# Will this change to a Trainium2 kernel pass its check?

The kernel runs 3 model parts in a row (gte, moonl, ernie) on the 8 cores of one Trainium2 chip. It is written with Tile and Bass and kept as a source tree under src/, which a build step joins into one file. The check builds it, runs it in the instruction-level simulator with the race detector on, and compares the outputs with a reference. The source before the change passes.

## The change

~~~diff
--- a/src/common/consts.py
+++ b/src/common/consts.py
@@ -9,7 +9,7 @@
 PLAN = stack(
     CONST, CONST_END,
     ("id_f", (P, P), F32), ("id", (P, P), BF), ("ones", (P, P), BF), ("mask_f", (P, P), F32), ("mask", (P, P), BF), ("swap_f", (P, P), F32),
-    ("b_rows", (2, 256), BF), ("qkb", (P, 4), F32), ("pick", (P, 2), F32), ("par_rows", (NROWS, P), BF), ("par", (P, NROWS), F32), ("ecs_rows", (1, 128), BF), ("ecs_rep", (1, 2, 64, 2), BF), ("ecs", (P, 2), F32), ("eps", (P, 2), F32), ("zero", (P, 256), BF),
+    ("b_rows", (2, 256), BF), ("qkb", (P, 4), F32), ("pick", (P, 2), F32), ("par_rows", (NROWS, P), BF), ("par", (P, NROWS), F32), ("ecs_rows", (1, 128), BF), ("ecs_rep", (1, 2, 64, 2), BF), ("ecs", (P, 2), F32), ("eps", (P, 2), F32), ("zero", (P, 16), BF), ("hello", (16, 8, 16), BF),
 )
 def tables(nc):
     r, i = np.divmod(np.arange(P), 16)
--- a/src/common/exchange.py
+++ b/src/common/exchange.py
@@ -6,6 +6,8 @@
 GOT = 16
 def to_all(k, dst, src, arrived, kind, pattern, **sizes):
     k.nc.gpsimd.remote_dma_broadcast_einops(dst, src, remote_sem=arrived, local_sem=k.s.sent, sizes=sizes or None, **{kind: pattern})
+def hello(k):
+    to_all(k, k.c.hello[:], k.c.zero[0:16, 0:16], k.s.hi, "repeat", "R p f -> S p R f")
 def to_partner(k, dst, src, arrived):
     for arm in k.nc.gpsimd.switch_core_id(n=ARMS):
         peer = get_hbm_peer(arm.pa)
--- a/src/common/sems.py
+++ b/src/common/sems.py
@@ -9,7 +9,7 @@
     "rod", "rop", "mt8", "mtp", "mtc", "lt", "la", "lx", "lz", "ltt", "rk", "rq", "qx", "lp", "kn", "ke", "qo", "ko", "rx", "y1", "y3",
     "kp", "kev_a", "kev_d", "eq", "er", "erp", "es", "em", "emp", "ew", "ev", "en", "eo", "ex", "eg", "eh", "ed", "ef", "ey",
     "rwp", "rw",
-    "xa", "xx1", "xp1", "l0", "xk", "xl", "xn", "xr", "xm", "xx2", "xp2", "l1", "xy", "xo", "xh", "x2A", "xf", "sent",
+    "hi", "xa", "xx1", "xp1", "l0", "xk", "xl", "xn", "xr", "xm", "xx2", "xp2", "l1", "xy", "xo", "xh", "x2A", "xf", "sent",
     "done0", "done1", "done2",
 )
 def make(tc):
--- /dev/null
+++ b/src/common/warm.py
@@ -0,0 +1,5 @@
+from src.common.isa import spread
+def keep(k, n, bank):
+    for _ in range(n):
+        k.nc.tensor.matmul(k.bank.f32(bank, 512).rearrange("p (x n) -> p x n", x=4), k.c.ones[:], spread(k.c.ones[:], 1, 4), start=True, stop=True)
+
--- a/src/ernie/keys.py
+++ b/src/ernie/keys.py
@@ -16,7 +16,7 @@
     s = k.s
     engine, copy, sem = (k.nc.scalar, k.nc.scalar.copy, s.kev_a) if g % 2 else (k.nc.vector, k.nc.vector.tensor_copy, s.kev_d)
     if g < 2:
-        engine.wait_ge(s.sent, 10 * SENT)
+        engine.wait_ge(s.sent, 11 * SENT)
     engine.wait_ge(s.kp, g + 1)
     first = GROUPS[g][0]
     copy(k.e.kT[:, first : first + len(GROUPS[g])].rearrange("p t n -> p (t n)"), bank(k, g)).then_inc(sem, 1)
--- a/src/gte/qkv.py
+++ b/src/gte/qkv.py
@@ -20,6 +20,7 @@
         elif b == 1:
             pe.wait_ge(s.xt_a, 2)
             pe.wait_ge(s.xt_d, 3)
+            pe.wait_ge(s.tab, 2)
         else:
             pe.wait_ge(s.wh, 8)
         cols = bass.ds(mine * 320, 320) if b == 2 else slice(320 * b, 320 * b + 320)
@@ -30,7 +31,6 @@
             last.then_inc(s.qk, 1)
     landed(k, pe, "wv")
     landed(k, pe, "bv")
-    pe.wait_ge(s.tab, 2)
     for i, (_, tiles) in enumerate(VBANKS):
         if i == 2:
             pe.wait_ge(s.raw, 1)
--- a/src/gte/turn.py
+++ b/src/gte/turn.py
@@ -1,6 +1,8 @@
 from src.common.isa import ALU, spread
 from src.common.stream import landed
+from src.common import warm
 from src.gte.loads import ORDER
+WARM = (2, 2, 2, 2, 4)
 def place(engine_copy, dst, src, tile):
     for part in range(2):
         col = (128 * tile - 128 + 64 * part) % 640
@@ -8,9 +10,9 @@
         last = engine_copy(out, src[:, :, 64 * part : 64 * part + 64].rearrange("p t (j r) -> p t r j", r=8))
     return last
 def x_bank(k, n):
-    return k.bank.bf(n % 2, 768).rearrange("p (t n) -> p t n", t=6)
+    return k.bank.all[:, 1024 * (n % 2) : 1024 * (n % 2) + 1024].rearrange("p (b n) -> p b n", b=2)[:, :, 0:384].rearrange("p b (t n) -> p b t n", t=3)
 def table_bank(k, j):
-    return k.bank.bf(2 + j, 640)
+    return k.bank.bf(6 + j, 640)
 def pe(k):
     pe, g, s = k.nc.tensor, k.g, k.s
     pe.wait_ge(s.boot, 17)
@@ -19,8 +21,9 @@
         if n >= 2:
             pe.wait_ge(s.xt_a if n % 2 else s.xt_d, n // 2)
         for t in range(6):
-            last = pe.transpose(x_bank(k, n)[:, t, :], g.x[:, tile, t::6], k.c.id[:])
+            last = pe.matmul(x_bank(k, n)[:, t // 3, t % 3, :], g.x[:, tile, t::6], k.c.id[:], start=True, stop=True)
         last.then_inc(s.xp, 1)
+        warm.keep(k, WARM[n], 5)
     pe.wait_ge(s.par_in, 64)
     for part in range(2):
         last = pe.transpose(k.bank.bf(4, 2, at=2 * part), k.c.b_rows[:, 128 * part : 128 * part + 128], k.c.id[:2, :2])
@@ -39,7 +42,9 @@
     last.then_inc(s.own, 1)
 def evacuate(k, engine_copy, engine, n, sem):
     engine.wait_ge(k.s.xp, n + 1)
-    place(engine_copy, k.g.xT[:], x_bank(k, n), ORDER[n]).then_inc(sem, 1)
+    for b in range(2):
+        last = place(engine_copy, k.g.xT[:, 3 * b : 3 * b + 3], x_bank(k, n)[:, b], ORDER[n])
+    last.then_inc(sem, 1)
 def table(k, engine_copy, engine, j, dst):
     engine.wait_ge(k.s.csp, j + 2)
     for tile in range(5):
--- a/src/moonl/attn.py
+++ b/src/moonl/attn.py
@@ -41,7 +41,7 @@
     attention.pe(k, a)
 def pool(k):
     m = k.m
-    k.nc.gpsimd.wait_ge(k.s.sent, 8 * SENT)
+    k.nc.gpsimd.wait_ge(k.s.sent, 9 * SENT)
     k.nc.gpsimd.wait_ge(k.s.nm, 5)
     exchange.to_all(k, m.mixR[:], m.mix[:], k.s.xm, "rearrange", "R (S i) b n -> S (b i) R n", i=16)
 
--- a/src/moonl/proj.py
+++ b/src/moonl/proj.py
@@ -65,7 +65,7 @@
     rotate(dve, s.rq, 0, (m.qr[:, 0], m.qr[:, 1]), halves[:, :, 0], halves[:, :, 1], cos, sin, [m.mt[:, j] for j in range(4)])
 def pool(k):
     pool, m, s = k.nc.gpsimd, k.m, k.s
-    pool.wait_ge(s.sent, 3 * SENT)
+    pool.wait_ge(s.sent, 4 * SENT)
     pool.wait_ge(s.lx, 1)
     exchange.to_all(k, m.krA[64:96], m.krT[64:96, :], s.xk, "repeat", "R p f -> S p R f")
     pool.wait_ge(s.lz, 1)
--- a/src/schedule.py
+++ b/src/schedule.py
@@ -1,5 +1,6 @@
 from types import SimpleNamespace
 from src.common import arena, attention, consts, params, sems, stream
+from src.common import exchange, warm
 from src.common.exchange import FIRST_GOT, SENT
 from src.ernie import attn as e_attn
 from src.ernie import keys as e_keys
@@ -56,12 +57,13 @@
     consts.pool_loads(k)
     g_turn.pool(k)
     g_qkv.pool(k)
+    exchange.hello(k)
     attention.pool(k, k.ga)
     g_attn.pool(k)
     g_oproj.pool(k)
-    m_inp.pool(k)
     for t in range(8):
         m_reorder.pool(k, t)
+    m_inp.pool(k)
     g_mlp.pool(k)
     m_proj.pool(k)
     m_lift.pool(k)
@@ -74,9 +76,11 @@
     e_oproj.pool(k)
     m_rows.pool(k)
     e_mlp.pool(k)
-    nc.gpsimd.wait_ge(s.sent, 17 * SENT)
+    nc.gpsimd.wait_ge(s.sent, 18 * SENT)
 def pe(k):
     k.pid_pe = k.nc.tensor.partition_id()
+    k.nc.tensor.wait_ge(k.s.ones, 1)
+    warm.keep(k, 4, 7)
     g_turn.pe(k)
     g_qkv.pe(k)
     g_attn.pe(k, k.ga)
~~~

## Review

The diff shrinks the tile zero from 256 to 16 columns, adds the tile hello and moves PE's wait for s.tab. Who writes zero and ones in src/common/consts.py, in which order, and which semaphores are raised?

~~~text
$ cat -n src/common/consts.py | sed -n '1,80p'
1	import numpy as np
2	from src.common.arena import CONST, CONST_END, stack
3	from src.common.isa import BF, F32, P
4	BIG = -float(2**100)
5	ROWS = {"gte_g_a": (0, 6), "gte_b_a": (6, 6), "gte_g_m": (12, 6), "gte_b_m": (18, 6), "moonl_g_a": (24, 8), "moonl_g_m": (32, 8),
6	        "moonl_g_c": (40, 2), "ernie_g_a": (42, 8), "ernie_g_m": (50, 8)}
7	NROWS = 58
8	PARAMS = 13
9	PLAN = stack(
10	    CONST, CONST_END,
11	    ("id_f", (P, P), F32), ("id", (P, P), BF), ("ones", (P, P), BF), ("mask_f", (P, P), F32), ("mask", (P, P), BF), ("swap_f", (P, P), F32),
12	    ("b_rows", (2, 256), BF), ("qkb", (P, 4), F32), ("pick", (P, 2), F32), ("par_rows", (NROWS, P), BF), ("par", (P, NROWS), F32), ("ecs_rows", (1, 128), BF), ("ecs_rep", (1, 2, 64, 2), BF), ("ecs", (P, 2), F32), ("eps", (P, 2), F32), ("zero", (P, 256), BF),
13	)
14	def tables(nc):
15	    r, i = np.divmod(np.arange(P), 16)
16	    token = 8 * i + r
17	    mask = np.where(token[:, None] >= token[None, :], 0.0, BIG).astype(np.float32)
18	    swap = np.zeros((P, P), np.float32)
19	    even = np.arange(0, P, 2)
20	    swap[even + 1, even] = -1.0
21	    swap[even, even + 1] = 1.0
22	    return {"id_f": nc.inline_tensor(np.eye(P, dtype=np.float32), "id_tab"), "mask_f": nc.inline_tensor(mask, "mask_tab"),
23	            "swap_f": nc.inline_tensor(swap, "swap_tab")}
24	def col(k, name):
25	    row, n = ROWS[name]
26	    return k.c.par[:, row : row + n]
27	def act_loads(k):
28	    nc, c, ins, s = k.nc, k.c, k.ins, k.s
29	    nc.scalar.dma_start(c.id_f[:], k.tables["id_f"][:, :]).then_inc(s.boot, 16)
30	    nc.scalar.wait_ge(s.ones, 1)
31	    for j, n in enumerate("qk"):
32	        rows = c.b_rows[j : j + 1, :].rearrange("o (b x h d) -> o b x h d", b=2, x=2, h=2)
33	        bias = ins[f"gte_b_{n}"][:].unsqueeze(0).rearrange("o (h x d) -> o x h d", h=3, x=2)
34	        nc.scalar.dma_start(rows[:, 0], bias[:, :, 0:2]).then_inc(s.par_in, 16)
35	        nc.scalar.dma_start(rows[:, 1, :, 0], bias[:, :, 2]).then_inc(s.par_in, 16)
36	def pool_loads(k):
37	    c, ins, s = k.c, k.ins, k.s
38	    moves = [(c.par_rows[row : row + n, :], ins[name][:].rearrange("(t p) -> t p", p=P)) for name, (row, n) in ROWS.items()]
39	    moves += [(c.ecs_rows[:, 64 * j : 64 * j + 64], ins[f"ernie_{n}"][:, :]) for j, n in enumerate(("cos", "sin"))]
40	    moves += [(getattr(c, n)[:], k.tables[n][:, :]) for n in ("mask_f", "swap_f")]
41	    for dst, src in moves:
42	        k.nc.gpsimd.dma_start(dst, src).then_inc(s.prm, 16)
43	    assert len(moves) == PARAMS
44	def pool(k):
45	    nc, c, s = k.nc, k.c, k.s
46	    nc.gpsimd.memset(c.b_rows[:], 0.0)
47	    nc.gpsimd.memset(c.zero[:], 0.0)
48	    nc.gpsimd.memset(c.eps[:, 0:1], 1e-5)
49	    nc.gpsimd.memset(c.eps[:, 1:2], 1e-6)
50	    nc.gpsimd.memset(c.ones[:], 1.0).then_inc(s.ones, 1)
~~~

Zero and ones are memset on Pool in consts.py lines 47 and 50, with s.ones raised once by line 50; act_loads waits for it. Which lines in src read zero, wait for s.ones, s.tab, s.own, s.sent, s.hi, s.xp and s.csp?

~~~text
$ grep -rnE 'c\.zero|s\.ones|s\.tab\b|s\.sent|s\.hi\b|s\.own\b|s\.csp|s\.xp\b' src
src/gte/turn.py:23:        last.then_inc(s.xp, 1)
src/gte/turn.py:27:    last.then_inc(s.csp, 1)
src/gte/turn.py:32:        last.then_inc(s.csp, 1)
src/gte/turn.py:39:    last.then_inc(s.own, 1)
src/gte/turn.py:41:    engine.wait_ge(k.s.xp, n + 1)
src/gte/turn.py:44:    engine.wait_ge(k.s.csp, j + 2)
src/gte/turn.py:47:    last.then_inc(k.s.tab, 1)
src/gte/turn.py:57:    nc.vector.wait_ge(s.csp, 1)
src/gte/turn.py:67:    k.nc.scalar.wait_ge(k.s.own, 1)
src/gte/turn.py:68:    k.nc.scalar.copy(k.g.xoT[:].rearrange("p t n -> p (t n)"), k.bank.bf(1, 480)).then_inc(k.s.own, 1)
src/gte/attn.py:39:    k.nc.tensor.wait_ge(k.s.ones, 2)
src/gte/qkv.py:33:    pe.wait_ge(s.tab, 2)
src/gte/qkv.py:50:    act.wait_ge(s.ones, 2)
src/gte/qkv.py:67:    dve.wait_ge(s.tab, 2)
src/gte/qkv.py:84:    pool.memset(g.v[:, :, :, 64:65], 1.0).then_inc(s.ones, 1)
src/gte/oproj.py:37:    dve.wait_ge(s.own, 2)
src/ernie/mlp.py:41:    k.nc.gpsimd.memset(k.e.x2A[:, 1:8, :], 0.0).then_inc(k.s.ones, 1)
src/ernie/mlp.py:42:    k.nc.gpsimd.memset(k.e.parts[:, 1:8, :], 0.0).then_inc(k.s.ones, 1)
src/ernie/mlp.py:43:    k.nc.gpsimd.wait_ge(k.s.ones, 5)
src/ernie/keys.py:19:        engine.wait_ge(s.sent, 10 * SENT)
src/moonl/proj.py:68:    pool.wait_ge(s.sent, 3 * SENT)
src/moonl/attn.py:40:    pe.wait_ge(s.ones, 3)
src/moonl/attn.py:44:    k.nc.gpsimd.wait_ge(k.s.sent, 8 * SENT)
src/moonl/lift.py:39:    pool.memset(m.mv[:, :, :, 64:65], 1.0).then_inc(s.ones, 1)
src/moonl/lift.py:40:    pool.wait_ge(s.ones, 3)
src/schedule.py:31:    items = g_loads.own(k) + m_loads.queries(k)
src/schedule.py:77:    nc.gpsimd.wait_ge(s.sent, 17 * SENT)
src/common/consts.py:30:    nc.scalar.wait_ge(s.ones, 1)
src/common/consts.py:47:    nc.gpsimd.memset(c.zero[:], 0.0)
src/common/consts.py:50:    nc.gpsimd.memset(c.ones[:], 1.0).then_inc(s.ones, 1)
src/common/exchange.py:8:    k.nc.gpsimd.remote_dma_broadcast_einops(dst, src, remote_sem=arrived, local_sem=k.s.sent, sizes=sizes or None, **{kind: pattern})
src/common/exchange.py:12:        k.nc.gpsimd.remote_dma(dst, src, remote_sem=arrived, local_sem=k.s.sent, pid=peer.peer_pid, routing_id=peer.peer_routing_id,
src/common/exchange.py:23:            k.nc.gpsimd.remote_dma(slots[r], src, remote_sem=arrived, local_sem=k.s.sent, pid=first.pnc, routing_id=first.rid, dma_engine_mask=mask)
src/common/exchange.py:26:            k.nc.gpsimd.sem_inc(k.s.sent, SENT - FIRST_BITS.get(r, 0))
~~~

The diff changes PE code in src/gte/turn.py, src/schedule.py and src/gte/qkv.py; in the last the wait for s.tab moves from before the V banks to b == 1. What does this file write to which banks, who evacuates them, and what waits protect the banks?

~~~text
$ cat -n src/gte/qkv.py | sed -n '1,80p'
1	from concourse import bass
2	from src.common.isa import ACT, ALU, spread
3	from src.common.stream import landed
4	BANKS = ((4, 5), (6, 7), (0, 1))
5	VBANKS = ((2, (0, 1)), (3, (2, 3)), (4, (4,)))
6	def block_bank(k, b, part):
7	    return k.bank.f32(BANKS[b][part], 320)
8	def v_bank(k, i):
9	    bank, tiles = VBANKS[i]
10	    return k.bank.f32(bank, 192 * len(tiles)).rearrange("p (t n) -> p t n", n=192)
11	def pe(k):
12	    pe, g, s = k.nc.tensor, k.g, k.s
13	    mine = k.pid_pe % 2
14	    for b in range(3):
15	        if b == 0:
16	            pe.wait_ge(s.xt_d, 2)
17	            pe.wait_ge(s.xt_a, 1)
18	            pe.wait_ge(s.wh, 4)
19	            pe.wait_ge(s.par, 1)
20	        elif b == 1:
21	            pe.wait_ge(s.xt_a, 2)
22	            pe.wait_ge(s.xt_d, 3)
23	        else:
24	            pe.wait_ge(s.wh, 8)
25	        cols = bass.ds(mine * 320, 320) if b == 2 else slice(320 * b, 320 * b + 320)
26	        w = g.wqh if b == 2 else g.wkh
27	        for part in range(2):
28	            for t in range(6):
29	                last = pe.matmul(block_bank(k, b, part), w[:, t, part, :], g.xT[:, t, cols], start=t == 0, stop=t == 5)
30	            last.then_inc(s.qk, 1)
31	    landed(k, pe, "wv")
32	    landed(k, pe, "bv")
33	    pe.wait_ge(s.tab, 2)
34	    for i, (_, tiles) in enumerate(VBANKS):
35	        if i == 2:
36	            pe.wait_ge(s.raw, 1)
37	        for j, tile in enumerate(tiles):
38	            pe.matmul(v_bank(k, i)[:, j], k.c.ones[0:1, :], g.bv[:], start=True, stop=False)
39	            for t in range(6):
40	                last = pe.matmul(v_bank(k, i)[:, j], g.xT[:, t, tile * 128 : tile * 128 + 128], g.wv[:, t, :], start=False, stop=t == 5)
41	        last.then_inc(s.vp, 1)
42	def act(k):
43	    act, g, s = k.nc.scalar, k.g, k.s
44	    act.wait_ge(s.par, 1)
45	    for b in range(3):
46	        for part in range(2):
47	            act.wait_ge(s.qk, 2 * b + part + 1)
48	            j = 2 * part + (b < 2)
49	            act.activation(g.raw[:, b, part, :], block_bank(k, b, part), ACT.Identity, bias=k.c.qkb[:, j : j + 1]).then_inc(s.raw, 1)
50	    act.wait_ge(s.ones, 2)
51	    for i, (_, tiles) in enumerate(VBANKS):
52	        act.wait_ge(s.vp, i + 1)
53	        act.copy(g.v[:, tiles[0] : tiles[-1] + 1, :, 0:64], v_bank(k, i).rearrange("p t (h d) -> p t h d", h=3)).then_inc(s.vv, 1)
54	def rotate(k, b, out, cols):
55	    dve, g, s = k.nc.vector, k.g, k.s
56	    both = lambda ap: spread(ap, 1, 2)
57	    dve.wait_ge(s.rp, 4 * b)
58	    dve.wait_ge(s.raw, 2 * b + 2)
59	    x = g.raw[:, b]
60	    dve.tensor_tensor(g.t[:, 1][0:64], x[64:128], both(g.sinT[64:128, cols]), op=ALU.mult).then_inc(s.rp, 1)
61	    dve.tensor_tensor(g.t[:, 1][64:128], x[0:64], both(g.sinT[0:64, cols]), op=ALU.mult).then_inc(s.rp, 1)
62	    dve.tensor_tensor(g.t[:, 0], x, both(g.cosT[:, cols]), op=ALU.mult).then_inc(s.rp, 1)
63	    dve.wait_ge(s.rp, 4 * b + 3)
64	    dve.tensor_tensor(out, g.t[:, 0], g.t[:, 1], op=ALU.add).then_inc(s.rp, 1)
65	def dve(k):
66	    dve, g, s = k.nc.vector, k.g, k.s
67	    dve.wait_ge(s.tab, 2)
68	    for b in range(2):
69	        cols = slice(320 * b, 320 * b + 320)
70	        rotate(k, b, g.kk[:, :, cols], cols)
71	    rotate(k, 2, g.q[:], bass.ds(k.pid_dve % 2 * 320, 320))
72	    dve.wait_ge(s.rp, 12)
73	    for j, (out, cols) in enumerate(((slice(0, 320), slice(0, 320)), (slice(320, 384), slice(256, 320)), (slice(384, 640), slice(0, 256)))):
74	        dve.tensor_scalar(g.qm[:, out], g.q[:, 0, cols], k.c.pick[:, min(j, 1) : min(j, 1) + 1], None, op0=ALU.mult).then_inc(s.rp, 1)
75	def pool(k):
76	    pool, g, s = k.nc.gpsimd, k.g, k.s
77	    for dst, src, name in ((g.wkh, g.wk, "wk"), (g.wqh, g.wq, "wq")):
78	        rows = dst[:].rearrange("p t b (x h d) -> p t b x h d", x=2, h=2)
79	        cols = src[:].rearrange("p t (h x d) -> p t h x d", h=3, x=2)
80	        landed(k, pool, name)
~~~

The lines in qkv.py 4 to 5 place the K and Q blocks in banks 4 to 7, 0 and 1, and V in banks 2, 3 and 4; the wait for s.tab 2 at line 33 moves before banks 6 and 7. What do turn.py's tables, own tile and x banks occupy and in what order do ACT, DVE and PE read and write them?

~~~text
$ cat -n src/gte/turn.py | sed -n '1,75p'
1	from src.common.isa import ALU, spread
2	from src.common.stream import landed
3	from src.gte.loads import ORDER
4	def place(engine_copy, dst, src, tile):
5	    for part in range(2):
6	        col = (128 * tile - 128 + 64 * part) % 640
7	        out = dst[:, :, col : col + 64].rearrange("p t (r j) -> p t r j", r=8)
8	        last = engine_copy(out, src[:, :, 64 * part : 64 * part + 64].rearrange("p t (j r) -> p t r j", r=8))
9	    return last
10	def x_bank(k, n):
11	    return k.bank.bf(n % 2, 768).rearrange("p (t n) -> p t n", t=6)
12	def table_bank(k, j):
13	    return k.bank.bf(2 + j, 640)
14	def pe(k):
15	    pe, g, s = k.nc.tensor, k.g, k.s
16	    pe.wait_ge(s.boot, 17)
17	    for n, tile in enumerate(ORDER):
18	        landed(k, pe, f"x{tile}")
19	        if n >= 2:
20	            pe.wait_ge(s.xt_a if n % 2 else s.xt_d, n // 2)
21	        for t in range(6):
22	            last = pe.transpose(x_bank(k, n)[:, t, :], g.x[:, tile, t::6], k.c.id[:])
23	        last.then_inc(s.xp, 1)
24	    pe.wait_ge(s.par_in, 64)
25	    for part in range(2):
26	        last = pe.transpose(k.bank.bf(4, 2, at=2 * part), k.c.b_rows[:, 128 * part : 128 * part + 128], k.c.id[:2, :2])
27	    last.then_inc(s.csp, 1)
28	    pe.wait_ge(s.cs4, 3)
29	    for j in range(2):
30	        for tile in range(5):
31	            last = pe.transpose(table_bank(k, j)[:, 128 * tile : 128 * tile + 128], g.cs4[:, tile, j, :], k.c.id[:])
32	        last.then_inc(s.csp, 1)
33	def pe_own(k):
34	    pe, g, s = k.nc.tensor, k.g, k.s
35	    landed(k, pe, "xo")
36	    pe.wait_ge(s.dg, 8)
37	    for t in range(6):
38	        last = pe.transpose(k.bank.bf(1, 480)[:, 80 * t : 80 * t + 80], g.xo[:, t * 128 : t * 128 + 128], k.c.id[:80, :80])
39	    last.then_inc(s.own, 1)
40	def evacuate(k, engine_copy, engine, n, sem):
41	    engine.wait_ge(k.s.xp, n + 1)
42	    place(engine_copy, k.g.xT[:], x_bank(k, n), ORDER[n]).then_inc(sem, 1)
43	def table(k, engine_copy, engine, j, dst):
44	    engine.wait_ge(k.s.csp, j + 2)
45	    for tile in range(5):
46	        last = place(engine_copy, dst[:].unsqueeze(1), table_bank(k, j)[:, 128 * tile : 128 * tile + 128].unsqueeze(1), tile)
47	    last.then_inc(k.s.tab, 1)
48	def dve(k):
49	    nc, c, s = k.nc, k.c, k.s
50	    nc.vector.wait_ge(s.boot, 16)
51	    nc.vector.tensor_copy(c.id[:], c.id_f[:]).then_inc(s.boot, 1)
52	    for j in range(2):
53	        for q in range(4):
54	            nc.vector.memset(c.pick[32 * q : 32 * q + 32, j : j + 1], float(q % 2 == j))
55	    for n in (0, 2):
56	        evacuate(k, nc.vector.tensor_copy, nc.vector, n, s.xt_d)
57	    nc.vector.wait_ge(s.csp, 1)
58	    nc.vector.tensor_copy(c.qkb[:], k.bank.bf(4, 4)).then_inc(s.par, 1)
59	    evacuate(k, nc.vector.tensor_copy, nc.vector, 4, s.xt_d)
60	    table(k, nc.vector.tensor_copy, nc.vector, 0, k.g.cosT)
61	def act(k):
62	    nc, s = k.nc, k.s
63	    for n in (1, 3):
64	        evacuate(k, nc.scalar.copy, nc.scalar, n, s.xt_a)
65	    table(k, nc.scalar.copy, nc.scalar, 1, k.g.sinT)
66	def act_own(k):
67	    k.nc.scalar.wait_ge(k.s.own, 1)
68	    k.nc.scalar.copy(k.g.xoT[:].rearrange("p t n -> p (t n)"), k.bank.bf(1, 480)).then_inc(k.s.own, 1)
69	def pool(k):
70	    nc, g, s = k.nc, k.g, k.s
71	    rows = lambda j: g.cs4[:, :, j].rearrange("p t (h d) -> p t h d", h=4)
72	    landed(k, nc.gpsimd, "cos")
73	    nc.gpsimd.tensor_copy(rows(0), spread(g.cs[:, 0], 2, 4)).then_inc(s.cs4, 1)
74	    landed(k, nc.gpsimd, "sin")
75	    nc.gpsimd.tensor_copy(rows(1)[:, :, 0:2], spread(g.cs[:, 1], 2, 2)).then_inc(s.cs4, 1)
~~~

In src/schedule.py the diff adds the call of hello and one call of warm.keep, and moves m_inp.pool after the reorder loop; the other warm.keep call is in turn.py. Which calls stand on SP and Pool, and in which order?

~~~text
$ cat -n src/schedule.py | sed -n '1,80p'
1	from types import SimpleNamespace
2	from src.common import arena, attention, consts, params, sems, stream
3	from src.common.exchange import FIRST_GOT, SENT
4	from src.ernie import attn as e_attn
5	from src.ernie import keys as e_keys
6	from src.ernie import loads as e_loads
7	from src.ernie import mlp as e_mlp
8	from src.ernie import oproj as e_oproj
9	from src.ernie import plan as e_plan
10	from src.ernie import qkv as e_qkv
11	from src.gte import attn as g_attn
12	from src.gte import loads as g_loads
13	from src.gte import mlp as g_mlp
14	from src.gte import oproj as g_oproj
15	from src.gte import plan as g_plan
16	from src.gte import qkv as g_qkv
17	from src.gte import rows as g_rows
18	from src.gte import turn as g_turn
19	from src.moonl import attn as m_attn
20	from src.moonl import inp as m_inp
21	from src.moonl import lift as m_lift
22	from src.moonl import loads as m_loads
23	from src.moonl import mlp as m_mlp
24	from src.moonl import oproj as m_oproj
25	from src.moonl import plan as m_plan
26	from src.moonl import proj as m_proj
27	from src.moonl import reorder as m_reorder
28	from src.moonl import rows as m_rows
29	def loads(k):
30	    s, gate = k.s, stream.gate
31	    items = g_loads.own(k) + m_loads.queries(k)
32	    items += [gate(s.nm, 3)] + g_loads.up_w(k)
33	    items += [gate(s.no, 1)] + g_loads.down_w(k) + m_loads.latent(k) + m_loads.out_w(k)[:4]
34	    items += [gate(s.pt, 1), gate(s.up, 4)] + m_loads.out_w(k)[4:] + m_loads.gate_w(k)
35	    items += [gate(s.rq, 6), gate(s.qx, 1)] + m_loads.up_w(k)[:5]
36	    items += [gate(s.nm, 5)] + m_loads.up_w(k)[5:]
37	    items += [gate(s.no, 5)] + m_loads.down_w(k) + e_loads.keys(k)
38	    items += [gate(s.pt, 2)] + e_loads.proj(k) + e_loads.values(k) + e_loads.out_w(k) + e_loads.mlp_w(k)
39	    return items
40	def sp(k):
41	    nc, s = k.nc, k.s
42	    first = g_loads.inputs(k) + g_loads.out_w(k) + g_loads.gate_w(k)
43	    stream.issue(k, first, window=sems.RING)
44	    k.pid = nc.sync.partition_id()
45	    rest = loads(k)
46	    k.at = stream.places(first + rest)
47	    stream.issue(k, rest, len(first))
48	    for arrived, n, done in ((s.l0, 2, s.done0), (s.l1, 4, s.done1)):
49	        nc.sync.wait_ge(s.rw, n)
50	        nc.sync.wait_ge(arrived, FIRST_GOT)
51	        nc.sync.nop().then_inc(done, 1)
52	def pool(k):
53	    nc, s = k.nc, k.s
54	    consts.pool(k)
55	    g_qkv.pool_zeros(k)
56	    consts.pool_loads(k)
57	    g_turn.pool(k)
58	    g_qkv.pool(k)
59	    attention.pool(k, k.ga)
60	    g_attn.pool(k)
61	    g_oproj.pool(k)
62	    m_inp.pool(k)
63	    for t in range(8):
64	        m_reorder.pool(k, t)
65	    g_mlp.pool(k)
66	    m_proj.pool(k)
67	    m_lift.pool(k)
68	    g_rows.pool(k)
69	    attention.pool(k, k.ma)
70	    e_mlp.clear(k)
71	    m_attn.pool(k)
72	    m_oproj.pool(k)
73	    m_mlp.pool(k)
74	    e_oproj.pool(k)
75	    m_rows.pool(k)
76	    e_mlp.pool(k)
77	    nc.gpsimd.wait_ge(s.sent, 17 * SENT)
78	def pe(k):
79	    k.pid_pe = k.nc.tensor.partition_id()
80	    g_turn.pe(k)
~~~

The diff adds hello to src/common/exchange.py, ahead of the other sends, and raises four totals of s.sent by one. Which sends raise s.sent, and by how much?

~~~text
$ cat -n src/common/exchange.py | sed -n '1,50p'
1	from concourse.replica_groups import PhysicalAddress, get_dma_mask_from_physical, get_hbm_peer, logical_to_physical_core_id
2	ARMS = 128
3	SENT = 16
4	FIRST_BITS = {1: 16, 2: 16, 3: 16, 4: 8, 5: 8, 6: 8, 7: 8}
5	FIRST_GOT = sum(FIRST_BITS.values())
6	GOT = 16
7	def to_all(k, dst, src, arrived, kind, pattern, **sizes):
8	    k.nc.gpsimd.remote_dma_broadcast_einops(dst, src, remote_sem=arrived, local_sem=k.s.sent, sizes=sizes or None, **{kind: pattern})
9	def to_partner(k, dst, src, arrived):
10	    for arm in k.nc.gpsimd.switch_core_id(n=ARMS):
11	        peer = get_hbm_peer(arm.pa)
12	        k.nc.gpsimd.remote_dma(dst, src, remote_sem=arrived, local_sem=k.s.sent, pid=peer.peer_pid, routing_id=peer.peer_routing_id,
13	                               dma_engine_mask=peer.peer_dma_mask)
14	def route_to_first(arm):
15	    first = PhysicalAddress.from_phys(logical_to_physical_core_id(arm.logical - arm.logical % 8))
16	    return first, get_dma_mask_from_physical(arm.pa.phys, first.phys)
17	def to_first(k, slots, src, arrived):
18	    for arm in k.nc.gpsimd.switch_core_id(n=ARMS):
19	        r = arm.logical % 8
20	        if r:
21	            first, mask = route_to_first(arm)
22	            assert mask.bit_count() == FIRST_BITS[r], (arm.logical, mask)
23	            k.nc.gpsimd.remote_dma(slots[r], src, remote_sem=arrived, local_sem=k.s.sent, pid=first.pnc, routing_id=first.rid, dma_engine_mask=mask)
24	            k.nc.gpsimd.sem_inc(arrived, FIRST_GOT)
25	        if r == 0 or FIRST_BITS[r] < SENT:
26	            k.nc.gpsimd.sem_inc(k.s.sent, SENT - FIRST_BITS.get(r, 0))
~~~

exchange.py adds SENT per local send; turn.py lines 43 to 47 raise s.tab after reading table banks. Open hazards: zero read by hello after a Pool memset, banks 6 and 7 freed by s.tab, moved m_inp. What does qkv.py's pool run ahead of hello, from line 75 on, and does it wait for the memset of zero?

~~~text
$ cat -n src/gte/qkv.py | sed -n '75,100p'
75	def pool(k):
76	    pool, g, s = k.nc.gpsimd, k.g, k.s
77	    for dst, src, name in ((g.wkh, g.wk, "wk"), (g.wqh, g.wq, "wq")):
78	        rows = dst[:].rearrange("p t b (x h d) -> p t b x h d", x=2, h=2)
79	        cols = src[:].rearrange("p t (h x d) -> p t h x d", h=3, x=2)
80	        landed(k, pool, name)
81	        for x in range(2):
82	            pool.tensor_copy(rows[:, :, 0, x], cols[:, :, 0:2, x]).then_inc(s.wh, 1)
83	            pool.tensor_copy(rows[:, :, 1, x, 0], cols[:, :, 2, x]).then_inc(s.wh, 1)
84	    pool.memset(g.v[:, :, :, 64:65], 1.0).then_inc(s.ones, 1)
85	def pool_zeros(k):
86	    g = k.g
87	    for w in (g.wkh, g.wqh):
88	        k.nc.gpsimd.memset(w[:].rearrange("p t b (x h d) -> p t b x h d", x=2, h=2)[:, :, 1, :, 1], 0.0)
89	    k.nc.gpsimd.memset(g.diag[:, 7, :], 0.0)
~~~

The schedule lines to 80 showed the Pool order but not PE, ACT and DVE in full. In src/schedule.py from line 78 on, in what order do turn, own, qkv and attention stand on each engine?

~~~text
$ cat -n src/schedule.py | sed -n '78,157p'
78	def pe(k):
79	    k.pid_pe = k.nc.tensor.partition_id()
80	    g_turn.pe(k)
81	    g_qkv.pe(k)
82	    g_attn.pe(k, k.ga)
83	    g_turn.pe_own(k)
84	    params.pe(k)
85	    g_oproj.pe(k)
86	    g_mlp.pe(k)
87	    m_inp.pe(k)
88	    m_proj.pe(k)
89	    g_rows.pe(k)
90	    m_lift.pe(k)
91	    m_attn.pe(k, k.ma)
92	    m_oproj.pe(k)
93	    m_mlp.pe(k, lambda g: [e_keys.pe(k, n) for n in range(3 * g, 3 * g + 3)])
94	    e_qkv.pe(k)
95	    e_attn.pe(k)
96	    m_rows.pe(k)
97	    e_oproj.pe(k)
98	    e_mlp.pe(k)
99	    e_mlp.finish_pe(k)
100	def act(k):
101	    consts.act_loads(k)
102	    k.nc.scalar.preload_act_table_set("natural_log_exp_and_others")
103	    g_turn.act(k)
104	    g_qkv.act(k)
105	    attention.act(k, k.ga)
106	    g_turn.act_own(k)
107	    g_oproj.act(k)
108	    g_mlp.act(k)
109	    m_inp.act(k)
110	    m_proj.act(k)
111	    m_lift.act(k)
112	    attention.act(k, k.ma)
113	    m_oproj.act(k)
114	    m_mlp.act(k, lambda g: [e_keys.take(k, n) for n in range(3 * g, 3 * g + 3) if n % 2])
115	    e_qkv.act(k)
116	    e_attn.act(k)
117	    e_oproj.act(k)
118	    e_mlp.act(k)
119	def dve(k):
120	    k.pid_dve = k.nc.vector.partition_id()
121	    g_turn.dve(k)
122	    g_qkv.dve(k)
123	    attention.dve(k, k.ga)
124	    params.dve(k)
125	    g_oproj.dve(k)
126	    g_mlp.dve(k, lambda g: [m_reorder.dve(k, t) for t in (2 * g, 2 * g + 1)])
127	    m_inp.dve(k)
128	    m_proj.dve(k)
129	    g_rows.dve(k)
130	    m_lift.dve(k)
131	    attention.dve(k, k.ma)
132	    m_oproj.dve(k)
133	    m_mlp.dve(k, lambda g: [e_keys.take(k, n) for n in range(3 * g, 3 * g + 3) if n % 2 == 0])
134	    e_qkv.dve(k)
135	    e_attn.dve(k)
136	    m_rows.dve(k)
137	    e_oproj.dve(k)
138	    e_mlp.dve(k)
139	    e_mlp.finish_dve(k)
140	def run(tc, ins, outs):
141	    nc = tc.nc
142	    k = SimpleNamespace(tc=tc, nc=nc, ins=ins, outs=outs, s=sems.make(tc), bank=arena.Banks(nc), tables=consts.tables(nc))
143	    k.c, k.g, k.m, k.e = (arena.place(nc, p) for p in (consts.PLAN, g_plan.PLAN, m_plan.PLAN, e_plan.PLAN))
144	    k.ga, k.ma = g_attn.describe(k), m_attn.describe(k)
145	    with tc.tile_critical(name="layers"):
146	        for program in (sp, pool, pe, act, dve):
147	            program(k)
148	    out = outs[0][:, :].rearrange("(j r) d -> j r d", r=8)
149	    with tc.If(k.pid == 0):
150	        nc.sync.dma_start(out[16:80], k.g.land0[0:64])
151	        nc.sync.dma_start(out[0:16], k.g.land0[64:80])
152	        nc.sync.dma_start(outs[1][:, :].rearrange("(i r) d -> i r d", r=8), k.m.land1[:])
153	    nc.scalar.dma_start(outs[2][:, :], k.e.erows[:])
~~~

The schedule change puts m_inp.pool after the eight m_reorder.pool calls. Which semaphores do the functions in src/moonl/inp.py wait for and raise?

~~~text
$ grep -rnE . src/moonl/inp.py
1:from src.common.consts import col
2:from src.common.isa import ALU, cast, spread
3:from src.common.norms import rms_act, rms_dve, rms_pe
4:from src.common.stream import landed
5:TILES = [0, 1, 2, 3, 4, 5, 0, 1]
6:def x(k, first, last):
7:    return k.g.y0T[:, TILES[first] : TILES[last] + 1, 0:64]
8:def act(k):
9:    m = k.m
10:    k.nc.scalar.wait_ge(k.s.no, 3)
11:    rms_act(k, 2, 0, x(k, 0, 5), m.msq[:], m.mrs[:], k.bank.f32(0, 64), 8, k.c.eps[:, 1:2])
12:def pe(k):
13:    pe, m, s = k.nc.tensor, k.m, k.s
14:    pe.wait_ge(s.mt8, 1)
15:    pt = k.bank.bf(5, 128)
16:    for j in range(2):
17:        last = pe.transpose(pt[:, 64 * j : 64 * j + 64], m.tab8[:, j].rearrange("p r d -> p (r d)"), k.c.id[:64, :64])
18:    last.then_inc(s.mtp, 1)
19:    rms_pe(k, 2, 0, m.msq[:], k.bank.f32(0, 64), TILES)
20:def dve(k):
21:    dve, m, s = k.nc.vector, k.m, k.s
22:    gain = col(k, "moonl_g_a")
23:    dve.wait_ge(s.no, 3)
24:    dve.tensor_tensor(m.mxg[:, 0:6], x(k, 0, 5), cast(gain[:, 0:6], 64), op=ALU.mult)
25:    dve.tensor_tensor(m.mxg[:, 6:8], x(k, 6, 7), cast(gain[:, 6:8], 64), op=ALU.mult).then_inc(s.ng, 1)
26:    dve.wait_ge(s.mtp, 1)
27:    dve.tensor_copy(m.csT[:].rearrange("p j n -> p (j n)"), k.bank.bf(5, 128)).then_inc(s.mtc, 1)
28:    rms_dve(k, 2, 0, m.mxg[:], m.mrs[:], m.h[:])
29:def pool(k):
30:    pool, m, s = k.nc.gpsimd, k.m, k.s
31:    landed(k, pool, "mtab")
32:    pool.tensor_copy(m.tab8[:], spread(m.tab[:], 2, 8)).then_inc(s.mt8, 1)
~~~

What does src/moonl/reorder.py read, write, wait for and raise on Pool, and does it depend on something that the moved m_inp.pool produces?

~~~text
$ grep -rnE . src/moonl/reorder.py
1:from src.common.stream import landed
2:def source(k, t):
3:    return k.m.wq9[:, t + 1].rearrange("p j n -> p (j n)").rearrange("p (h r e) -> p h r e", h=2, r=8)
4:def dve(k, t):
5:    dve, m, s = k.nc.vector, k.m, k.s
6:    if t == 0:
7:        landed(k, dve, "mwq")
8:    else:
9:        dve.wait_ge(s.rop, 2 * t)
10:        dve.wait_ge(s.rod, t)
11:    out = m.wq9[:, t, 0:8].rearrange("p r (h e) -> p h r e", h=2)
12:    dve.tensor_copy(out, source(k, t)[:, :, :, 0:64]).then_inc(s.rod, 1)
13:def pool(k, t):
14:    pool, m, s = k.nc.gpsimd, k.m, k.s
15:    if t == 0:
16:        landed(k, pool, "mwq")
17:    else:
18:        pool.wait_ge(s.rod, t)
19:        pool.wait_ge(s.rop, 2 * t)
20:    for h in range(2):
21:        out = m.wq9[:, t, 8 + 2 * h : 10 + 2 * h].rearrange("p x (r d) -> p x r d", r=8)
22:        pool.tensor_copy(out, source(k, t)[:, h, :, 64:96].rearrange("p r (x d) -> p x r d", x=2)).then_inc(s.rop, 1)
~~~

On Pool, reorder.py waits for DVE's s.rod and inp.py raises s.mt8, which PE meets only after g_mlp; neither reads the other's tiles. qkv.py 75 to 84 waits for landed loads, not s.ones. What do docs say on whether a DMA issued by an engine is ordered after that engine's earlier compute writes?

~~~text
$ grep -rnE '([Ss]ame.engine|own engine|in.order|pipelin|drain|program order).*(DMA|dma|write|complet|read|semaphore|race|order)|(DMA|dma).*(race|same engine|same-engine|own engine|program order|drain)' docs
(library or docs, not printed)
~~~

Does the rest of g_turn.pool, from turn.py line 76, wait for anything that orders the memset of zero before hello?

~~~text
$ cat -n src/gte/turn.py | sed -n '69,100p'
69	def pool(k):
70	    nc, g, s = k.nc, k.g, k.s
71	    rows = lambda j: g.cs4[:, :, j].rearrange("p t (h d) -> p t h d", h=4)
72	    landed(k, nc.gpsimd, "cos")
73	    nc.gpsimd.tensor_copy(rows(0), spread(g.cs[:, 0], 2, 4)).then_inc(s.cs4, 1)
74	    landed(k, nc.gpsimd, "sin")
75	    nc.gpsimd.tensor_copy(rows(1)[:, :, 0:2], spread(g.cs[:, 1], 2, 2)).then_inc(s.cs4, 1)
76	    nc.gpsimd.tensor_scalar(rows(1)[:, :, 2:4], spread(g.cs[:, 1], 2, 2), -1.0, None, op0=ALU.mult).then_inc(s.cs4, 1)
~~~

The lines of g_turn.pool hold landed waits for cos and sin and no wait for s.ones; with qkv.py 75 to 84 none of the read Pool lines orders the memset of zero before hello. Does the check report a data race on zero, or does something unread order it?

## Verdict

1. Banks 6 and 7: the tables move there. The s.tab 2 wait stands before block b == 1, which writes 6 and 7. turn.py 43 to 47 raises s.tab after the reads, and ACT and DVE run turn before qkv. Closed, no cycle.
2. The x tiles become float in banks 0 to 3. Block 2 (banks 0, 1) and V (banks 2, 3) follow xt_a 2 and xt_d 3, and s.xt_* is raised after both halves. Closed. Warm writes to 5 and 7 are PE's own, before the blocks and tables.
3. s.sent: hello adds one send ahead of the four waits that grep listed, and each rises by one. Closed for counts.
4. m_inp.pool after reorder: reorder.py needs DVE's s.rod; PE waits for s.mt8 in m_inp.pe, after g_mlp.pe. No cycle seen in these lines. Load slots for mtab, the sizes in sems.py and arena.py: not read, open.
5. hello reads zero by remote DMA from Pool. Before, grep showed no reader of c.zero. The writer is the memset at consts.py 47; s.ones is raised at line 50. Pool lines up to hello (consts.py 36 to 50, turn.py 69 to 76, qkv.py 75 to 89) never wait for s.ones. Elsewhere lift.py 39 to 40 waits on its own s.ones. This weighs most: nothing read orders the DMA read after the memset, so a data race on zero is likely.

Forecast: data race.

## The check

~~~text
tile_stack_gte_moonl_ernie.py: 43 modules, 1633 lines
E   concourse.bass_interp.WorkerRaceCondition: Worker process crashed during simulation: 1 (exit code 1), 2 (exit code 1), 3 (exit code 1), 4 (exit code 1), 5 (exit code 1), 6 (exit code 1), 7 (exit code 1), 8 (exit code 1)
E   Worker 1 raised bass_rust.RaceCondition: Single-core race (core 0)
E   READ(timed_kernel/zero_109) without proper synchronization with prior op WRITE(timed_kernel/zero_109) which is Pool instruction #6, but this READ is only synchronized with Pool instructions through #4.
E   Prior Instruction I-582 :  PL Memset out=[dt.bfloat16@timed_kernel/zero_109_set:[[16, 128], [1, 16]]] mode=Const constant=0  layer=timed_kernel
E   Current Instruction I-618 :  PL RemoteDMABroadcastHostgenTriggerAnt out=[dt.bfloat16@timed_kernel/hello_110_set:[[128, 16], [1, 128]]] in=[dt.bfloat16@timed_kernel/zero_109_set:[[16, 16], [1, 16]]] contiguous_bytes=32 remote_sem=189 remote_sem_name=hi local_sem_update=SyncUpdate(sync_type='semaphore', id=207, ant_name='sent', update_mode='sem-add-imm', update_value=16, update_reg=None) src_stride_d=0 src_stride_i=262144 src_stride_j=0 dst_stride_s=32 dst_stride_i=262144 dst_stride_j=0 dim_i=16 dim_j=1 dst_shared=False cce=0 cce_dtype=0 replica_group_size=8 port_peer_only=False  layer=timed_kernel
E   Prior WRITE AP: PhysicalAccessPattern(ap=[[16, 128], [1, 16]], offset=0, dtype=dt.bfloat16, dynamic_ap_info=None, memref='timed_kernel/zero_109', memsetref='timed_kernel/zero_109_set', shape_register=None, bass_ap=None)
E   Current READ AP: PhysicalAccessPattern(ap=[[16, 16], [1, 16]], offset=0, dtype=dt.bfloat16, dynamic_ap_info=None, memref='timed_kernel/zero_109', memsetref='timed_kernel/zero_109_set', shape_register=None, bass_ap=None)
E   Shadow view of prior WRITE:5
E   Shadow view of current READ:202
E   Prior Instruction Traceback:
E     File "test_sim_stack_gte_moonl_ernie.py", line 1161, in test_tile_stack_gte_moonl_ernie
E       _rtest()
E     File "test_sim_stack_gte_moonl_ernie.py", line 867, in test_tile_stack_gte_moonl_ernie
E       _ret = tile_stack_gte_moonl_ernie_kernel(tc, ins, outs)
E     File "src/main.py:6, in tile_stack_gte_moonl_ernie_kernel
E       schedule__run(tc, ins, outs)
E     File "src/schedule.py:151, in schedule__run
E       program(k)
E     File "src/schedule.py:55, in schedule__pool
E       common_consts__pool(k)
E     File "src/common/consts.py:47, in common_consts__pool
E       nc.gpsimd.memset(c.zero[:], 0.0)
E   Current Instruction Traceback:
E     File "test_sim_stack_gte_moonl_ernie.py", line 1161, in test_tile_stack_gte_moonl_ernie
E       _rtest()
E     File "test_sim_stack_gte_moonl_ernie.py", line 867, in test_tile_stack_gte_moonl_ernie
E       _ret = tile_stack_gte_moonl_ernie_kernel(tc, ins, outs)
E     File "src/main.py:6, in tile_stack_gte_moonl_ernie_kernel
E       schedule__run(tc, ins, outs)
E     File "src/schedule.py:151, in schedule__run
E       program(k)
E     File "src/schedule.py:60, in schedule__pool
E       common_exchange__hello(k)
E     File "src/common/exchange.py:10, in common_exchange__hello
E       common_exchange__to_all(k, k.c.hello[:], k.c.zero[0:16, 0:16], k.s.hi, "repeat", "R p f -> S p R f")
E     File "src/common/exchange.py:8, in common_exchange__to_all
E       k.nc.gpsimd.remote_dma_broadcast_einops(dst, src, remote_sem=arrived, local_sem=k.s.sent, sizes=sizes or None, **{kind: pattern})
E     File "concourse/bass.py", line 830, in remote_dma_broadcast_einops
E   caused by RuntimeError: in instruction I-618: OpDebugInfo(OpDebugInfoData { op_name: None, tensorizer_id: None, filename: Some("tile_stack_gte_moonl_ernie.py"), lineno: Some(11), bass_funcname: Some("common_exchange__to_all"), kernel_name: Some("test_tile_stack_gte_moonl_ernie:timed_kernel"), 
E   (The other workers' errors are in this exception's `raised`, and on stderr.)
1 failed
~~~

## Finding the cause

The check reports a race on zero: the memset at consts.py 47 is Pool instruction 6, and the read in hello is synchronized only through 4. The move of m_inp.pool stayed open. How does src/common/stream.py make landed wait, and does a later load reuse a semaphore that m_inp.pool now reads later?

~~~text
$ cat -n src/common/stream.py | sed -n '1,70p'
1	from src.common.sems import RING
2	WINDOW = 4
3	def load(name, dst, src):
4	    return (name, dst, src)
5	def gate(sem, count):
6	    return (None, sem, count)
7	def places(items):
8	    at = {}
9	    for i, (name, _, _) in enumerate(x for x in items if x[0]):
10	        at.setdefault(name, []).append(i)
11	    return at
12	def issue(k, items, i=0, window=WINDOW):
13	    sp, ring = k.nc.sync, k.s.ring
14	    for name, a, b in items:
15	        if name is None:
16	            sp.wait_ge(a, b)
17	            continue
18	        for j in (i - RING, i - window):
19	            if j >= 0 and (j == i - window or window < RING):
20	                sp.wait_ge(ring[j % RING], 16 * (j // RING + 1))
21	        sp.dma_start(a, b).then_inc(ring[i % RING], 16)
22	        i += 1
23	def landed(k, engine, name):
24	    for i in k.at[name][-RING:]:
25	        engine.wait_ge(k.s.ring[i % RING], 16 * (i // RING + 1))
26	def rows(name, dst, src, tiles, step):
27	    view = src[:, :].rearrange("(t p) n -> p t n", p=128)
28	    return [load(name, dst[:, t : min(t + step, tiles)], view[:, t : min(t + step, tiles)]) for t in range(0, tiles, step)]
~~~

Which loads are named mtab and mwq in src?

~~~text
$ grep -rnE 'mtab|mwq|RING|"ones"|s\.mt8|\.tab8|m\.tab\b' src
src/moonl/proj.py:55:    rotate(dve, s.rk, 0, (m.kr[:, 0:16], m.kr[:, 16:32]), pk[:, 0:16], pk[:, 16:32], m.tab[:, 0, :], m.tab[:, 1, :], [m.kt[:, j] for j in range(4)])
src/moonl/reorder.py:7:        landed(k, dve, "mwq")
src/moonl/reorder.py:16:        landed(k, pool, "mwq")
src/moonl/loads.py:5:    return [load("mwq", k.m.wq9[:, t + 1].rearrange("p j n -> p (j n)"), view[:, t]) for t in range(8)]
src/moonl/loads.py:12:        out.append(load("mtab", m.tab[:, j, :], ins[f"moonl_{name}"][:, :].rearrange("(i r) d -> r i d", r=8)[bass.ds(k.pid, 1)].squeeze(0)))
src/moonl/inp.py:14:    pe.wait_ge(s.mt8, 1)
src/moonl/inp.py:17:        last = pe.transpose(pt[:, 64 * j : 64 * j + 64], m.tab8[:, j].rearrange("p r d -> p (r d)"), k.c.id[:64, :64])
src/moonl/inp.py:31:    landed(k, pool, "mtab")
src/moonl/inp.py:32:    pool.tensor_copy(m.tab8[:], spread(m.tab[:], 2, 8)).then_inc(s.mt8, 1)
src/schedule.py:44:    stream.issue(k, first, window=sems.RING)
src/common/stream.py:1:from src.common.sems import RING
src/common/stream.py:18:        for j in (i - RING, i - window):
src/common/stream.py:19:            if j >= 0 and (j == i - window or window < RING):
src/common/stream.py:20:                sp.wait_ge(ring[j % RING], 16 * (j // RING + 1))
src/common/stream.py:21:        sp.dma_start(a, b).then_inc(ring[i % RING], 16)
src/common/stream.py:24:    for i in k.at[name][-RING:]:
src/common/stream.py:25:        engine.wait_ge(k.s.ring[i % RING], 16 * (i // RING + 1))
src/common/consts.py:11:    ("id_f", (P, P), F32), ("id", (P, P), BF), ("ones", (P, P), BF), ("mask_f", (P, P), F32), ("mask", (P, P), BF), ("swap_f", (P, P), F32),
src/common/sems.py:2:RING = 12
src/common/sems.py:4:    "boot", "prm", "par_in", "par", "cs4", "wh", "xp", "xt_d", "xt_a", "csp", "tab", "own", "ones", "pcp", "pcd",
src/common/sems.py:17:    s.ring = [tc.alloc_semaphore(f"ring{i}") for i in range(RING)]
~~~

stream.py 18 to 25 shows a load counter that rises in rounds, with SP waiting for older rounds before reuse, so a later wait for mtab still finds its count. The missing order of zero should be cured here; does the kernel pass once hello waits for s.ones?

The message names a write of zero, Pool instruction 6 (the memset at consts.py 47), and a read of zero by the remote DMA in hello (exchange.py), synchronized with Pool only through instruction 4. The change added hello after g_qkv.pool in schedule.py, the first reader of zero. The Pool lines between them (turn.py 72 and 74, qkv.py 80) wait for landed loads, and none waits for s.ones. Pool raises s.ones after the memset, at consts.py 50, and again at qkv.py 84, both ahead of hello; the next raise, lift.py 39, stands after hello on Pool. A wait for count 2 in hello therefore orders the memset before the DMA reads it.

~~~diff
--- a/src/common/exchange.py
+++ b/src/common/exchange.py
@@ -7,6 +7,7 @@
 def to_all(k, dst, src, arrived, kind, pattern, **sizes):
     k.nc.gpsimd.remote_dma_broadcast_einops(dst, src, remote_sem=arrived, local_sem=k.s.sent, sizes=sizes or None, **{kind: pattern})
 def hello(k):
+    k.nc.gpsimd.wait_ge(k.s.ones, 2)
     to_all(k, k.c.hello[:], k.c.zero[0:16, 0:16], k.s.hi, "repeat", "R p f -> S p R f")
 def to_partner(k, dst, src, arrived):
     for arm in k.nc.gpsimd.switch_core_id(n=ARMS):
~~~

The race on zero should disappear, because both raises of s.ones precede the wait on Pool. The kernel likely passes; the placement in arena.py and the moved m_inp.pool are the parts not fully closed.

~~~text
tile_stack_gte_moonl_ernie.py: 43 modules, 1634 lines
E   concourse.bass_interp.WorkerRaceCondition: Worker process crashed during simulation: 1 (exit code 1), 2 (exit code 1), 3 (exit code 1), 4 (exit code 1), 5 (exit code 1), 6 (exit code 1), 7 (exit code 1), 8 (exit code 1)
E   Worker 1 raised bass_rust.SemaphoreRace: Pool (I-6711) clears semaphore 189:hi from 16 to 0 but is not ordered after these increments of it, which may then land after it:
E     core 0 (I-619) (incremented it to 2)
E     core 3 (I-619) (incremented it to 4)
E     core 2 (I-619) (incremented it to 6)
E     core 6 (I-619) (incremented it to 8)
E     core 1 (I-619) (incremented it to 10)
E     core 5 (I-619) (incremented it to 12)
E     core 4 (I-619) (incremented it to 14)
E     core 7 (I-619) (incremented it to 16)
E   (The other workers' errors are in this exception's `raised`, and on stderr.)
1 failed
~~~

The race on zero is gone; the check now reports that Pool clears hi while the eight increments of it are not ordered before the clear. Who waits for hi and for the other arrival semaphores, and with which count?

~~~text
$ grep -rnE 's\.hi\b|\bGOT\b|s\.sent, 18' src
src/gte/mlp.py:3:from src.common.exchange import GOT
src/gte/mlp.py:15:    pe.wait_ge(s.xx1, GOT)
src/gte/mlp.py:39:    dve.wait_ge(s.xp1, GOT)
src/gte/oproj.py:3:from src.common.exchange import GOT
src/gte/oproj.py:13:    pe.wait_ge(s.xa, GOT)
src/ernie/mlp.py:2:from src.common.exchange import FIRST_GOT, GOT
src/ernie/mlp.py:11:    pe.wait_ge(s.xh, GOT)
src/ernie/qkv.py:2:from src.common.exchange import GOT
src/ernie/qkv.py:9:    act.wait_ge(s.xy, GOT)
src/ernie/qkv.py:33:    dve.wait_ge(s.xy, GOT)
src/ernie/oproj.py:3:from src.common.exchange import GOT
src/ernie/oproj.py:33:    dve.wait_ge(s.xo, GOT)
src/moonl/mlp.py:2:from src.common.exchange import GOT
src/moonl/mlp.py:9:    pe.wait_ge(s.xx2, GOT)
src/moonl/mlp.py:33:    dve.wait_ge(s.xp2, GOT)
src/moonl/lift.py:1:from src.common.exchange import GOT
src/moonl/lift.py:28:    dve.wait_ge(s.xl, GOT)
src/moonl/lift.py:31:    dve.wait_ge(s.xn, GOT)
src/moonl/lift.py:32:    dve.wait_ge(s.xr, GOT)
src/moonl/lift.py:41:    pool.wait_ge(s.xk, GOT)
src/moonl/oproj.py:3:from src.common.exchange import GOT
src/moonl/oproj.py:15:    pe.wait_ge(s.xm, GOT)
src/schedule.py:79:    nc.gpsimd.wait_ge(s.sent, 18 * SENT)
src/common/exchange.py:6:GOT = 16
src/common/exchange.py:11:    to_all(k, k.c.hello[:], k.c.zero[0:16, 0:16], k.s.hi, "repeat", "R p f -> S p R f")
~~~

The grep shows a wait with GOT, 16, for other arrival semaphores such as xa and xm, and no wait for hi. The message counts eight increments of 2, to 16. Does a wait for hi at the end of Pool's program, beside the wait for sent, order the clear?

The message names Pool's clear of semaphore hi (I-6711), not ordered after the increments by I-619 of cores 0 to 7, each of 2, up to 16. The change passes k.s.hi to to_all as the arrival semaphore in hello (exchange.py 11), and the grep over src shows no wait for it. The wait on s.sent at schedule.py 79 covers this core's own sends, not the arrivals from the other cores, so an increment by a peer may land after the clear. GOT is 16 (exchange.py 6), the total of the eight increments of 2, so Pool can wait for hi to reach GOT at the end of its program.

~~~diff
--- a/src/schedule.py
+++ b/src/schedule.py
@@ -1,7 +1,7 @@
 from types import SimpleNamespace
 from src.common import arena, attention, consts, params, sems, stream
 from src.common import exchange, warm
-from src.common.exchange import FIRST_GOT, SENT
+from src.common.exchange import FIRST_GOT, GOT, SENT
 from src.ernie import attn as e_attn
 from src.ernie import keys as e_keys
 from src.ernie import loads as e_loads
@@ -76,6 +76,7 @@
     e_oproj.pool(k)
     m_rows.pool(k)
     e_mlp.pool(k)
+    nc.gpsimd.wait_ge(s.hi, GOT)
     nc.gpsimd.wait_ge(s.sent, 18 * SENT)
 def pe(k):
     k.pid_pe = k.nc.tensor.partition_id()
~~~

The wait for 16 is met by one send of each of the eight cores, all issued early, so no deadlock should arise and the clear of hi should be ordered. The kernel likely passes with matching outputs.

~~~text
tile_stack_gte_moonl_ernie.py: 43 modules, 1635 lines
Relative error of output 0 in the simulator: 3.661e-03
Relative error of output 1 in the simulator: 6.452e-03
Relative error of output 2 in the simulator: 8.163e-03
1 passed
~~~

The fix was run again with one part left out at a time (lines of the changed kernel):
- src/common/exchange.py:10: needed; without it: E   concourse.bass_interp.WorkerRaceCondition: Worker process crashed during simulation: 1 (exit code 1), 2 (exit code 1), 3 (exit code 1), 4 (exit code 1), 5 (exit code 1), 6 (exit code 1), 7 (exit c
- src/schedule.py:4: needed; without it: E   NameError: name 'GOT' is not defined
- src/schedule.py:79: needed; without it: E   concourse.bass_interp.WorkerRaceCondition: Worker process crashed during simulation: 2 (exit code 1), 3 (exit code 1), 4 (exit code 1), 5 (exit code 1), 6 (exit code 1), 7 (exit code 1), 8 (exit c

## Why

In src/common/exchange.py, hello sends tile zero by remote DMA from Pool, and no Pool wait on s.ones stood between the memset at consts.py 47 and that send; the first run ended in a RaceCondition on zero. With hello waiting for s.ones at 2, the next run named a SemaphoreRace: Pool's clear of hi was not ordered after eight increments of 2. With a wait for hi at GOT the check passed; leaving out either wait brought back a WorkerRaceCondition.

The verdict, data race, was right. The first try slipped in naming only arena.py and m_inp.pool as not closed: nothing in src waited for hi.

In these runs hello failed while the read of zero or the clear of hi lacked its wait, and passed with Pool waiting for s.ones before the send and for hi near its end.

Read before the verdict: src/common/consts.py:1-80, src/gte/qkv.py:1-80, src/gte/turn.py:1-75, src/schedule.py:1-80, src/common/exchange.py:1-50, src/gte/qkv.py:75-100, src/schedule.py:78-157, src/gte/turn.py:69-100.
